# Will this change to a Trainium2 kernel pass its check?

The kernel runs 3 model parts in a row (starcoder3, gmlpb, pe) on the 8 cores of one Trainium2 chip. It is written with Tile and Bass and kept as a source tree under src/, which a build step joins into one file. The check builds it, runs it in the instruction-level simulator with the race detector on, and compares the outputs with a reference. The source before the change passes.

## The change

~~~diff
--- a/src/star/order.py
+++ b/src/star/order.py
@@ -58,11 +58,11 @@
             qkv.scale_bias(s)
         if k == 16:
             s.m["tables"] = rope.tables(s, s.raw_tables, s.m["tables_raw"], 5, 64, True, s.wide, s.turn_ring, (s.cos, s.sin))
+            first.gain(s, 1, (s.pool, s.dve, s.act, s.pool, s.dve, s.act, s.pool, s.dve))
+            qkv.send_kv(s, 0, *next(qkv.block(s, 0, None, B(3))), B(3))
     out.load(s)
     up.load(s, 0, 20)
     s.m["rows_gone"] = [(s.dve, s.dve.n), (s.pe, s.pe.n)]
-    first.gain(s, 1, (s.pool, s.dve, s.act, s.pool, s.dve, s.act, s.pool, s.dve))
-    qkv.send_kv(s, 0, *next(qkv.block(s, 0, None, B(3))), B(3))
     s.m["h_free"] = s.exchange.signal("h_free", [s.m["acc", 0, 2]])
     s.preload(ACT.Exp)
     for j in range(3):
@@ -71,21 +71,19 @@
     accs = B(0, 1)
     s.score_ring, s.flip_ring, s.mix_ring = B(2, 3, 4), B(5, 6), B(7)
     qkv.send_kv(s, 1, *next(qkv.block(s, 1, None, accs)), accs)
-    for part in qkv.block(s, 1, 0, accs):
-        pass
-    qkv.evacuate(s, 1, 0, *part, accs)
-    qkv.rotate(s, 1, 0, s.flip_ring)
     s.sp.wait(s.m["kv_all", 1])
     down.load_bias(s)
     up.load(s, 20, 24)
     gplan.load_win(s, 0, 1, (0,))
-    qkv.receive_kv(s, 0)
-    qkv.rotate(s, 0, None, s.flip_ring)
-    qkv.turn_v(s, (0, 1, 2), s.flip_ring)
     units = _units(s)
-    for j in (1, 2):
-        for part in qkv.block(s, 1, j, accs):
-            next(units)
+    for j in range(3):
+        for third, part in enumerate(qkv.block(s, 1, j, accs)):
+            if (j, third) == (0, 0):
+                qkv.receive_kv(s, 0)
+                qkv.rotate(s, 0, None, s.flip_ring)
+                qkv.turn_v(s, (0, 1, 2), s.flip_ring)
+            else:
+                next(units)
         qkv.evacuate(s, 1, j, *part, accs)
         warm.keep(s, 3, accs.ids[accs.n % 2])
         qkv.rotate(s, 1, j, s.flip_ring)
@@ -115,7 +113,7 @@
 def back(s):
     B = s.banks.ring
     wo = B(0, 1)
-    for _ in range(5):
+    for _ in range(3):
         next(s.attention)
         warm.keep(s, 2, 1)
     for t in range(5):
~~~

## Review

The change moves first.gain and the send_kv of row block 0 in src/star/order.py and shortens a loop in back. What do the first 80 lines of src/star/order.py show about the order in front?

~~~text
$ cat -n src/star/order.py | sed -n '1,80p'
1	from src.common import consts, fold, rope, vectors, warm
2	from src.common.clock import Count
3	from src.common.kit import ACT
4	from src.gmlp import plan as gplan
5	from src.gmlp import enter, pos
6	from src.pe import plan as eplan
7	from src.star import attend, down, first, norm2, out, qkv, up
8	from src.star.config import N
9	def front(s):
10	    B = s.banks.ring
11	    s.m["eps"] = s.dve.mark(s.dve.e.memset(s.eps, 1e-5))
12	    first.load_first(s)
13	    _small_loads(s)
14	    s.preload(ACT.Sqrt)
15	    vectors.load(s)
16	    consts.build(s)
17	    fold.build(s)
18	    s.m["half"] = s.pool.mark(s.pool.e.memset(s.half, -0.5))
19	    s.turn_ring, s.unsettled = B(5, 6, 7), None
20	    first.stats(s, 0)
21	    first.sum_on_act(s, 2)
22	    first.normalise(s, 0)
23	    first.stats(s, 1)
24	    first.squares_on_act(s, 2)
25	    wide, A, D = B(4, 5, 6, 7, 0, 1, 2, 3), s.act, s.dve
26	    first.turn(s, 0, wide)
27	    warm.keep(s, 8, 1)
28	    first.load_rest(s)
29	    first.normalise(s, 1)
30	    first.turn(s, 1, wide)
31	    warm.keep(s, 8, 2)
32	    first.copy(s, 0, (D, D, D))
33	    first.copy(s, 1, (A, None, None))
34	    first.stats_from_sums(s, 2)
35	    first.normalise(s, 2)
36	    first.copy(s, 1, (None, A, A))
37	    first.turn(s, 2, wide)
38	    first.copy(s, 2, (A, D, D))
39	    warm.keep(s, 4, 3)
40	    qkv.own_weights(s)
41	    first.widen_gain(s)
42	    first.gain(s, 0, (s.pool, s.pool, s.pool, s.act))
43	    accs = [B(j).take(s.pe) for j in range(3)]
44	    for k in range(24):
45	        qkv.chunk(s, 0, k, accs)
46	        if k == 0:
47	            first.stats(s, 3)
48	        if k == 7:
49	            first.normalise(s, 3)
50	            first.turn(s, 3, s.turn_ring)
51	            first.copy(s, 3, (A, A, A))
52	            first.stats(s, 4)
53	        if k == 14:
54	            first.normalise(s, 4)
55	            first.turn(s, 4, s.turn_ring)
56	            first.copy(s, 4, (A, A, A))
57	            vectors.turn(s, s.turn_ring)
58	            qkv.scale_bias(s)
59	        if k == 16:
60	            s.m["tables"] = rope.tables(s, s.raw_tables, s.m["tables_raw"], 5, 64, True, s.wide, s.turn_ring, (s.cos, s.sin))
61	    out.load(s)
62	    up.load(s, 0, 20)
63	    s.m["rows_gone"] = [(s.dve, s.dve.n), (s.pe, s.pe.n)]
64	    first.gain(s, 1, (s.pool, s.dve, s.act, s.pool, s.dve, s.act, s.pool, s.dve))
65	    qkv.send_kv(s, 0, *next(qkv.block(s, 0, None, B(3))), B(3))
66	    s.m["h_free"] = s.exchange.signal("h_free", [s.m["acc", 0, 2]])
67	    s.preload(ACT.Exp)
68	    for j in range(3):
69	        qkv.evacuate(s, 0, j, *accs[j], B(j))
70	        qkv.rotate(s, 0, j, s.turn_ring)
71	    accs = B(0, 1)
72	    s.score_ring, s.flip_ring, s.mix_ring = B(2, 3, 4), B(5, 6), B(7)
73	    qkv.send_kv(s, 1, *next(qkv.block(s, 1, None, accs)), accs)
74	    for part in qkv.block(s, 1, 0, accs):
75	        pass
76	    qkv.evacuate(s, 1, 0, *part, accs)
77	    qkv.rotate(s, 1, 0, s.flip_ring)
78	    s.sp.wait(s.m["kv_all", 1])
79	    down.load_bias(s)
80	    up.load(s, 20, 24)
~~~

Lines 1 to 80 showed that the moved calls land between chunk 16 and chunk 17, while accs holds banks 0 to 2. What does the rest of src/star/order.py show about units, attention steps and back?

~~~text
$ cat -n src/star/order.py | sed -n '80,159p'
80	    up.load(s, 20, 24)
81	    gplan.load_win(s, 0, 1, (0,))
82	    qkv.receive_kv(s, 0)
83	    qkv.rotate(s, 0, None, s.flip_ring)
84	    qkv.turn_v(s, (0, 1, 2), s.flip_ring)
85	    units = _units(s)
86	    for j in (1, 2):
87	        for part in qkv.block(s, 1, j, accs):
88	            next(units)
89	        qkv.evacuate(s, 1, j, *part, accs)
90	        warm.keep(s, 3, accs.ids[accs.n % 2])
91	        qkv.rotate(s, 1, j, s.flip_ring)
92	    qkv.receive_kv(s, 1)
93	    qkv.rotate(s, 1, None, s.flip_ring)
94	    qkv.turn_v(s, (3, 4), s.flip_ring)
95	    s.attention = units
96	def _small_loads(s):
97	    raw = Count(s.tc, "tables_raw")
98	    for t, n in ((s.ga, "g_a"), (s.ba, "b_a")):
99	        raw.add(s.act.e.dma_start(out=t, in_=s.ins[N + n].rearrange("(p k) -> p k", p=128)), 16)
100	    for t, n in zip(s.raw_tables, ("cos", "sin")):
101	        s.m["tables_raw"] = raw.add(s.act.e.dma_start(out=t, in_=s.ins[N + n].rearrange("(p t) w -> p t w", p=128)), 16)
102	def _units(s):
103	    for u in range(18):
104	        if u < 15:
105	            attend.scores(s, u, s.score_ring)
106	            attend.start(s, u, s.score_ring)
107	        if u >= 3 and u % 3 == 2:
108	            attend.product(s, (u - 5) // 3, s.mix_ring)
109	            attend.send(s, (u - 5) // 3)
110	        if 1 <= u < 16:
111	            attend.finish(s, u - 1)
112	        if 2 <= u < 17:
113	            attend.turn(s, u - 2, s.flip_ring)
114	        yield
115	def back(s):
116	    B = s.banks.ring
117	    wo = B(0, 1)
118	    for _ in range(5):
119	        next(s.attention)
120	        warm.keep(s, 2, 1)
121	    for t in range(5):
122	        out.add_bias(s, t)
123	        for third, _ in enumerate(out.tile(s, t, wo)):
124	            next(s.attention, None)
125	            if t in (2, 3) and third == 1:
126	                norm2.turn(s, t - 2, s.flip_ring)
127	        norm2.send_stats(s, t)
128	        if t in (1, 2):
129	            norm2.normalise(s, t - 1)
130	            down.add_bias(s, t - 1)
131	    s.preload(ACT.Gelu_apprx_tanh)
132	    s.m["attention_over"] = [(s.pe, s.pe.n), (s.dve, s.dve.n), (s.act, s.act.n), (s.pool, s.pool.n), *s.m["mix_read"]]
133	    ring = B(2, 3, 4)
134	    s.down_ring = B(5, 6, 7)
135	    norm2.normalise(s, 2)
136	    for m in range(6):
137	        _whole(s, up.block(s, 0, m, ring))
138	        if m % 2:
139	            t = 2 + m // 2
140	            norm2.turn(s, t, s.flip_ring)
141	            down.add_bias(s, t)
142	            if t < 4:
143	                norm2.normalise(s, t + 1)
144	    down.send_residual(s)
145	    for m in range(6):
146	        _whole(s, up.block(s, 1, m, ring))
147	        if m == 0:
148	            up0_over = [(s.pe, s.pe.n)]
149	    s.sp.wait(s.m["h2", 4], *s.m["attention_over"], *(s.m["acc", 1, j] for j in range(3)), s.m["vT", 1], s.m["kv_read", 1])
150	    down.load(s, 0)
151	    gplan.load_wpos0(s, up0_over)
152	    gplan.load_wout(s, 0, 0)
153	    gplan.load_gains(s, 0)
154	    gplan.load_wout(s, 0, 1)
155	    gplan.load_win(s, 0, 1, (2,))
156	    gplan.load_rows(s, [(s.pe, s.pe.n)])
157	    gplan.load_win(s, 0, 0)
158	    down.load(s, 1)
159	    eplan.load_early(s, [(s.act, s.act.n)])
~~~

Of the moved calls, send_kv and block are qkv functions; first.gain belongs to first. What do the first 80 lines of src/star/qkv.py show about chunk, block, send_kv and receive_kv, and the banks and tiles they take?

~~~text
$ cat -n src/star/qkv.py | sed -n '1,80p'
1	from src.common import rope
2	from src.common.banks import half
3	from src.common.clock import Ring
4	from src.common.kit import ALU, ACT
5	from src.common.plan import region
6	from src.common.vectors import col
7	from src.star.config import N, SCALE, T, PASSES
8	def place(s):
9	    g = s.g
10	    s.q, s.k, s.vT, s.v = (g.take(n, sh) for n, sh in (("q", [128, 3, T]), ("k", [128, T]), ("vT", [128, T]), ("v", [128, 5, 128])))
11	    at = g.at_ - g.first
12	    s.rope_s = Ring([g.take(f"rope_s{i}", [128, 384]) for i in range(4)])
13	    s.rope_a, s.rope_b = (Ring([g.take(f"rope_{n}{i}", [128, 384]) for i in range(2)]) for n in "ab")
14	    s.x2s = region(s, "G", at).take("x2s", [80, 8, 384])
15	    c = region(s, "B", 18432)
16	    s.wkv_own = c.take("wkv_own", [128, 24, 64])
17	    s.kv_own = [c.take(f"kv_own{p}", [64, n]) for p, (_, n) in enumerate(PASSES)]
18	    s.kv_all = [c.take(f"kv_all{p}", [128, 2, n]) for p, (_, n) in enumerate(PASSES)]
19	def own_weights(s):
20	    s.dve.wait(*s.m["wkv"])
21	    for i, w in enumerate((s.wk, s.wv)):
22	        s.m["wkv_own"] = s.dve.mark(s.dve.e.tensor_copy(s.wkv_own[:, :, 32 * i : 32 * i + 32], w))
23	def _kv(s, p, k, ps):
24	    n = PASSES[p][1] // 2
25	    for h in range(2):
26	        last = s.pe.e.matmul(ps[64 * h : 64 * h + 64, :n], lhsT=s.wkv_own[:, k], rhs=s.hT[p][:, k, h * n : (h + 1) * n], start=k == 0, stop=k == 23)
27	    return last
28	def chunk(s, p, k, accs):
29	    pe = s.pe
30	    pe.wait(s.m["h", p][k], s.m["wq"][k])
31	    n = PASSES[p][1]
32	    for j in range(3):
33	        last = pe.e.matmul(accs[j][1][:, :n], lhsT=s.wq[:, k, j * 128 : (j + 1) * 128], rhs=s.hT[p][:, k], start=k == 0, stop=k == 23)
34	        if k == 23:
35	            s.m["acc", p, j] = pe.mark(last)
36	def block(s, p, j, ring):
37	    pe = s.pe
38	    n = PASSES[p][1]
39	    i, ps = ring.take(pe)
40	    pe.wait(s.m["wkv_own"])
41	    for k in range(24):
42	        pe.wait(s.m["h", p][k])
43	        if j is None:
44	            last = _kv(s, p, k, ps)
45	        else:
46	            last = pe.e.matmul(ps[:, :n], lhsT=s.wq[:, k, j * 128 : (j + 1) * 128], rhs=s.hT[p][:, k], start=k == 0, stop=k == 23)
47	        if j is not None and k % 8 == 7 and k < 23:
48	            yield
49	    s.m[("kv", p) if j is None else ("acc", p, j)] = pe.mark(last)
50	    yield i, ps
51	def send_kv(s, p, i, ps, ring):
52	    n = PASSES[p][1] // 2
53	    s.dve.wait(s.m["kv", p])
54	    for h in range(2):
55	        mark = s.dve.mark(s.dve.e.tensor_copy(s.kv_own[p][:, h * n : (h + 1) * n], ps[64 * h : 64 * h + 64, :n]))
56	    ring.give(i, mark)
57	    def parts_of(rank):
58	        to = slice(32 * (rank % 4), 32 * (rank % 4) + 32)
59	        return [(s.kv_all[p][to, v], s.kv_own[p][32 * v : 32 * v + 32, :]) for v in range(2)]
60	    s.m["kv_all", p] = s.exchange.to_group(f"kv{p}", parts_of, [mark])
61	    s.m["kv_read", p] = s.exchange.read
62	def receive_kv(s, p):
63	    act, (t0, n) = s.act, PASSES[p]
64	    act.wait(s.m["kv_all", p], s.m["vec"])
65	    slot, k = s.rope_s.take(act)
66	    mark = act.mark(act.e.activation(k[:, :n], s.kv_all[p][:, 0], ACT.Identity, bias=col(s, N + "b_k"), scale=1.0))
67	    s.m["raw_qk", p, None] = (slot, k, mark)
68	    s.m["vT", p] = act.mark(act.e.activation(s.vT[:, t0 : t0 + n], s.kv_all[p][:, 1], ACT.Identity, bias=col(s, N + "b_v"), scale=1.0))
69	def evacuate(s, p, j, i, ps, ring):
70	    n, act = PASSES[p][1], s.act
71	    act.wait(s.m["acc", p, j], s.m["vec"])
72	    slot, q = s.rope_s.take(act)
73	    mark = act.mark(act.e.activation(q[:, :n], ps[:, :n], ACT.Identity, bias=s.bq_scaled[:, j : j + 1], scale=SCALE))
74	    ring.give(i, mark)
75	    s.m["raw_qk", p, j] = (slot, q, mark)
76	def rotate(s, p, j, ring):
77	    slot, q, mark = s.m["raw_qk", p, j]
78	    t0, n = PASSES[p]
79	    out = s.k[:, t0 : t0 + n] if j is None else s.q[:, j, t0 : t0 + n]
80	    turned = rope.apply(s, s.c["rot_half"], s.m["rot_half"], q[:, :n], mark, s.cos[:, t0 : t0 + n], s.sin[:, t0 : t0 + n], s.m["tables"], out, ring, [s.rope_a, s.rope_b])
~~~

src/star/qkv.py lines 8 to 18 place kv_own and kv_all in region B at 18432, and lines 36 to 61 give block and send_kv. Hazards: earlier contents of region B and peers writing kv_all early, hT[1] and its gain, rows_gone, engine order, bank 3, and score or q order. src/star/order.py line 64 calls first.gain and line 28 first.load_rest. What do the first 80 lines of src/star/first.py show about tile placement and the marks they set?

~~~text
$ cat -n src/star/first.py | sed -n '1,80p'
1	from src.common.banks import half
2	from src.common.clock import Ring
3	from src.common.kit import F32, ALU, ACT
4	from src.common.plan import region
5	from src.star.config import N, TILES, D
6	def place(s):
7	    f, b, d = region(s, "F"), region(s, "B"), region(s, "D")
8	    s.x = Ring([f.take(f"xin{i}", [128, D]) for i in range(4)])
9	    s.wq = b.take("wq", [128, 24, 384])
10	    s.wk, s.wv = s.early.take("wk", [128, 24, 32]), s.early.take("wv", [128, 24, 32])
11	    s.hT = (d.take("hTa", [128, 24, 384]), d.take("hTb", [128, 24, 256]))
12	    s.ln_junk = region(s, "D", 18432).take("ln_junk", [128, D])
13	    s.gab = s.early.take("gab", [128, 2, 24], F32)
14	    s.ln_small = s.early.take("ln_small", [128, TILES, 44], F32)
15	def load_first(s):
16	    s.m["x"], s.m["wq"] = {}, []
17	    for t in range(3):
18	        _load_x(s, t)
19	    by_partition = lambda n: s.ins[N + n].rearrange("(p k) n -> p k n", p=128)
20	    s.m["wkv"] = [s.stream.load(t, by_partition(n)) for t, n in ((s.wk, "w_k"), (s.wv, "w_v"))]
21	    _load_wq(s, 0)
22	def load_rest(s):
23	    _load_x(s, 3)
24	    _load_wq(s, 1)
25	    _load_x(s, 4)
26	    _load_wq(s, 2)
27	    _load_wq(s, 3)
28	def _load_wq(s, g):
29	    k = slice(6 * g, 6 * g + 6)
30	    s.m["wq"] += [s.stream.load(s.wq[:, k], s.ins[N + "w_q"].rearrange("(p k) n -> p k n", p=128)[:, k])] * 6
31	def _load_x(s, t):
32	    i, slot, free = s.x.open()
33	    cuts = (0, D // 2, D) if t == 0 else (0, D)
34	    src = s.ins[N + "x"][t * 128 : (t + 1) * 128, :]
35	    s.m["x"][t] = (i, slot, [s.stream.load(slot[:, a:b], src[:, a:b], free) for a, b in zip(cuts, cuts[1:])])
36	def stats(s, t):
37	    dve, act, (_, x, loaded), sm = s.dve, s.act, s.m["x"][t], s.ln_small[:, t]
38	    for k in range(6):
39	        dve.wait(loaded[-1] if k > 2 else loaded[0])
40	        last = dve.e.bn_stats(sm[:, 6 * k : 6 * k + 6], x[:, k * 512 : (k + 1) * 512])
41	    dve.wait(dve.mark(last))
42	    mv = dve.mark(dve.e.bn_aggr(sm[:, 36:38], sm[:, 0:36].rearrange("p (a b) -> p a b", b=6)))
43	    act.wait(mv, s.m["eps"])
44	    s.m["ln_sd", t] = act.mark(act.e.activation(sm[:, 38:39], sm[:, 37:38], ACT.Sqrt, bias=s.eps, scale=1.0))
45	def sum_on_act(s, t):
46	    act, (_, x, loaded), sm = s.act, s.m["x"][t], s.ln_small[:, t]
47	    act.wait(*loaded)
48	    s.m["ln_sum"] = act.mark(act.e.activation(s.ln_junk, x, ACT.Copy, accum_out=sm[:, 40:41]))
49	def squares_on_act(s, t):
50	    act, (_, x, _), sm = s.act, s.m["x"][t], s.ln_small[:, t]
51	    act.wait(s.m["ln_sum"])
52	    s.m["ln_sums"] = act.mark(act.e.activation(s.ln_junk, x, ACT.Square, accum_out=sm[:, 41:42]))
53	def stats_from_sums(s, t):
54	    dve, act, sm = s.dve, s.act, s.ln_small[:, t]
55	    dve.wait(s.m["ln_sums"])
56	    dve.wait(dve.mark(dve.e.tensor_scalar(sm[:, 36:38], sm[:, 40:42], 1.0 / D, None, ALU.mult)))
57	    dve.wait(dve.mark(dve.e.scalar_tensor_tensor(sm[:, 42:43], sm[:, 36:37], sm[:, 36:37], sm[:, 37:38], ALU.mult, ALU.subtract)))
58	    act.wait(dve.mark(dve.e.tensor_scalar(sm[:, 42:43], sm[:, 42:43], 0.0, None, ALU.min)))
59	    s.m["ln_sd", t] = act.mark(act.e.activation(sm[:, 38:39], sm[:, 42:43], ACT.Sqrt, bias=s.eps, scale=-1.0))
60	def normalise(s, t):
61	    dve, (i, x, _), sm = s.dve, s.m["x"][t], s.ln_small[:, t]
62	    dve.wait(s.m["ln_sd", t])
63	    dve.wait(dve.mark(dve.e.reciprocal(sm[:, 39:40], sm[:, 38:39])))
64	    for piece in range(3):
65	        c = x[:, piece * 1024 : (piece + 1) * 1024]
66	        s.m["xn", t] = dve.mark(dve.e.tensor_scalar(c, c, sm[:, 36:37], sm[:, 39:40], ALU.subtract, ALU.mult))
67	def turn(s, t, ring):
68	    i, x, _ = s.m["x"][t]
69	    x, s.m["turned", t] = x.rearrange("p (q k) -> p k q", k=24), []
70	    for piece in range(3):
71	        b, ps = ring.take(s.pe)
72	        s.pe.wait(s.m["xn", t], s.m["ident"])
73	        for k in range(8):
74	            last = s.pe.e.transpose(half(ps)[:, k * 128 : (k + 1) * 128], x[:, piece * 8 + k], s.c["ident"])
75	        s.m["turned", t].append((ring, b, ps, s.pe.mark(last)))
76	    s.x.give(i, s.m["turned", t][-1][3])
77	def copy(s, t, clocks):
78	    p, c = (0, t) if t < 3 else (1, t - 3)
79	    for piece, (ring, b, ps, done) in enumerate(s.m["turned", t]):
80	        clock = clocks[piece]
~~~

Region B, placed in src/star/qkv.py line 15, may hold other tiles. Which lines of src/ ask for a region, and at which offset?

~~~text
$ grep -rnE 'region\(|PASSES =|^T =|T, |REGIONS' src
src/pe/config.py:2:T, D, TILES = 384, 1024, 3
src/pe/mlp.py:3:from src.pe.config import T, TILES
src/pe/plan.py:5:from src.pe.config import N, T, D, TILES
src/pe/plan.py:7:    f, a, c, d, e = region(s, "F"), region(s, "A", 21504), region(s, "C", 6144), region(s, "D"), region(s, "E")
src/pe/plan.py:9:    early = region(s, "A", 27648)
src/pe/plan.py:14:    under = lambda x, name, shape, dtype=F32: region(s, "F", x).take(name, shape, dtype)
src/pe/plan.py:15:    s.etmp = Ring([region(s, "A", 21504 + 3072 * i).take(f"etmp{i}", [128, 2, T], F32) for i in range(2)])
src/pe/plan.py:16:    s.ehT, s.eh2, s.elm = a.take("ehT", [128, 8, T]), a.take("eh2", [128, 8, T]), a.take("elm", [128, D])
src/pe/plan.py:30:    s.ejunk = region(s, "F", 24 * 1024 + 1792).take("ejunk", [128, 128])
src/pe/plan.py:32:    s.ebd = region(s, "E", 18432).take("ebd", [48, D])
src/pe/plan.py:33:    s.ebo = region(s, "F", 24 * 1024 + 1536).take("ebo", [128, 128])
src/pe/plan.py:34:    s.all2 = [s.nc.dram_tensor(f"all2_{h}", [T, 512], s.y2.dtype) for h in range(2)]
src/pe/plan.py:36:    g = region(s, "G", 2304, 4864)
src/pe/plan.py:39:    q = region(s, "G", s.xown_byte, s.xown_byte + 4096)
src/pe/plan.py:40:    r = region(s, "G", s.xown_byte + 8192, s.q_byte)
src/pe/attend.py:2:from src.pe.config import HEAD, T, TILES, UNITS
src/pe/attend.py:12:    s.m["estarted", u] = softmax.start(s, b, ps, T, mark, ring, s.e_soft)
src/pe/attend.py:20:    i, pT, credit = s.epT_now
src/pe/attend.py:25:    slot, pT, _ = s.epT_now
src/pe/qkv.py:5:from src.pe.config import N, SCALE, T, TILES
src/pe/qkv.py:22:        s.m["evT"] = dve.mark(dve.e.tensor_scalar(s.evT, ps[:, :T], bias, None, ALU.add))
src/pe/out.py:4:from src.pe.config import N, T, D, TILES
src/schedule.py:29:    g = s.g = region(s, "G")
src/schedule.py:37:    early = s.early = region(s, "B", 28 * 1024)
src/common/kit.py:3:ALU, ACT, AX = mybir.AluOpType, mybir.ActivationFunctionType, mybir.AxisListType
src/common/plan.py:12:def region(s, span, first=0, last=None):
src/common/softmax.py:3:from src.common.kit import F32, ALU, ACT, AX
src/gmlp/plan.py:5:    s.win = [region(s, x).take(f"win{b}", [128, 2, 4, 1536]) for b, x in enumerate("EF")]
src/gmlp/plan.py:7:    s.wout = [[region(s, *x).take(f"wout{b}_{h}", [128, 6, 512]) for h, x in enumerate(p)] for b, p in enumerate(places)]
src/gmlp/plan.py:8:    d = region(s, "D")
src/gmlp/plan.py:13:    old = region(s, "G", s.xown_byte)
src/gmlp/plan.py:20:    s.gpT = region(s, "D", over).take("gpT", [128, 12, 64])
src/star/down.py:7:    b = region(s, "B")
src/star/down.py:9:    s.bd = region(s, "E", 24576).take("bd", [128, 384])
src/star/down.py:10:    s.part = [region(s, "C").take("part0", [128, TILES, 512])]
src/star/down.py:11:    s.part += [region(s, "A", 5120 * (j % SLOTS)).take(f"part{j}", [128, TILES, 512]) for j in range(1, 6)]
src/star/down.py:12:    s.got = [region(s, "G", s.xown_byte + 4096).take("got0", [128, TILES, 512])]
src/star/down.py:13:    s.got += [region(s, x, at).take(f"got{j}", [128, TILES, 512]) for j, x, at in ((1, "B", 0), (2, "B", 6144), (3, "D", 24576), (4, "B", 12288), (5, "D", 14336))]
src/star/down.py:14:    s.y0 = region(s, "C").take("y0", [80, D])
src/star/first.py:7:    f, b, d = region(s, "F"), region(s, "B"), region(s, "D")
(59 lines in all)
~~~

The lines so far showed wq at offset 0 of region B and early at 28*1024. What do the remaining lines of src/star/first.py show about copy and gain?

~~~text
$ cat -n src/star/first.py | sed -n '77,125p'
77	def copy(s, t, clocks):
78	    p, c = (0, t) if t < 3 else (1, t - 3)
79	    for piece, (ring, b, ps, done) in enumerate(s.m["turned", t]):
80	        clock = clocks[piece]
81	        if clock is None:
82	            continue
83	        clock.wait(done, s.m["ln_sums"] if p else None)
84	        out = s.hT[p][:, piece * 8 : piece * 8 + 8, c * 128 : (c + 1) * 128]
85	        src = half(ps).rearrange("p (k t) -> p k t", k=8)
86	        s.m["raw", p, piece, c] = clock.mark(clock.e.copy(out, src) if clock is s.act else clock.e.tensor_copy(out, src))
87	        ring.give(b, s.m["raw", p, piece, c])
88	def widen_gain(s):
89	    s.dve.wait(s.m["tables_raw"])
90	    for i, t in enumerate((s.ga, s.ba)):
91	        s.m["gab"] = s.dve.mark(s.dve.e.tensor_copy(s.gab[:, i], t))
92	def gain(s, p, turns):
93	    s.m["h", p] = []
94	    for k in range(24):
95	        e = turns[k % len(turns)]
96	        e.wait(s.m["gab"], *(s.m["raw", p, k // 8, c] for c in range((3, 2)[p])))
97	        h, g, b = s.hT[p][:, k], s.gab[:, 0, k : k + 1], s.gab[:, 1, k : k + 1]
98	        ins = e.e.activation(h, h, ACT.Identity, bias=b, scale=g) if e is s.act else e.e.tensor_scalar(h, h, g, b, ALU.mult, ALU.add)
99	        s.m["h", p].append(e.mark(ins))
~~~

Which tiles and rings do scores, start, finish, turn, product and send use in src/star/attend.py?

~~~text
$ cat -n src/star/attend.py | sed -n '1,75p'
1	from src.common import softmax
2	from src.common.clock import Ring
3	from src.common.plan import region
4	from src.star.config import TILES
5	UNITS = [(t, h) for t in range(TILES) for h in range(3)]
6	def place(s):
7	    f = region(s, "F")
8	    s.soft = softmax.rings(f, "sm", 512)
9	    s.pT = Ring([f.take(f"pT{i}", [128, 4, 3, 128]) for i in range(2)])
10	    s.mix = [f.take(f"mix{t}", [128, 3, 128]) for t in range(TILES)]
11	    d = region(s, "D")
12	    s.mixall = [d.take(f"mixall{t}", [128, 8, 3, 128]) for t in range(TILES)]
13	    s.m["mix_read"] = []
14	def span(t):
15	    first = 0 if t < 4 else 1
16	    return first, t + 1 - first
17	def scores(s, u, ring):
18	    t, h = UNITS[u]
19	    r0, nb = span(t)
20	    n, pe = nb * 128, s.pe
21	    b, ps = ring.take(pe)
22	    need = [s.m["qk", p, j] for p in range(1 if t < 3 else 2) for j in (None, h)]
23	    pe.wait(*need, s.m["diag"], s.m["edge"], s.m["ident"])
24	    pe.e.matmul(ps[:, :n], lhsT=s.q[:, h, t * 128 : (t + 1) * 128], rhs=s.k[:, r0 * 128 : r0 * 128 + n], start=True, stop=False)
25	    if t >= 3:
26	        pe.e.matmul(ps[:, :128], lhsT=s.c["ident"], rhs=s.c["edge"], start=False, stop=False)
27	    last = pe.e.matmul(ps[:, n - 128 : n], lhsT=s.c["ident"], rhs=s.c["diag"], start=False, stop=True)
28	    s.m["s", u] = (b, ps, n, pe.mark(last))
29	def start(s, u, ring):
30	    b, ps, n, mark = s.m["s", u]
31	    if u == 0:
32	        for e in (s.dve, s.act):
33	            e.wait(s.m["rows_gone"])
34	    s.m["started", u] = softmax.start(s, b, ps, n, mark, ring, s.soft)
35	def finish(s, u):
36	    s.m["p", u] = softmax.finish(s, s.m["started", u], s.soft)
37	def turn(s, u, ring):
38	    t, h = UNITS[u]
39	    clock = s.act
40	    if h == 0:
41	        s.pT_now, s.m["pT"] = s.pT.open(), []
42	    i, pT, credit = s.pT_now
43	    clock.wait(*credit)
44	    nb = span(t)[1]
45	    s.m["pT"].append(softmax.turn(s, *s.m["p", u], nb, pT[:, :nb, h], ring, clock, s.soft))
46	def product(s, t, ring):
47	    r0, nb = span(t)
48	    pe = s.pe
49	    slot, pT, _ = s.pT_now
50	    b, ps = ring.take(pe)
51	    pe.wait(*s.m["pT"], *(s.m["v", r0 + k] for k in range(nb)))
52	    for k in range(nb):
53	        last = pe.e.matmul(ps[:, :384], lhsT=s.v[:, r0 + k], rhs=pT[:, k], start=k == 0, stop=k == nb - 1)
54	    done = pe.mark(last)
55	    s.pT.give(slot, done)
56	    s.dve.wait(done)
57	    mark = s.dve.mark(s.dve.e.tensor_copy(s.mix[t], ps[:, :384].rearrange("p (h t) -> p h t", h=3)))
58	    ring.give(b, mark)
59	    s.m["mix", t] = mark
60	def send(s, t):
61	    s.m["mixall", t] = s.exchange.gather(f"mix{t}", s.mixall[t], s.mix[t], "R p h t -> S p R h t", [s.m["mix", t], s.m["h_free"]])
62	    s.m["mix_read"].append(s.exchange.read)
~~~

src/schedule.py places g at line 29 and early at line 37. Which other tiles does it set, and in which order are the phases placed?

~~~text
$ cat -n src/schedule.py | sed -n '1,80p'
1	from contextlib import ExitStack
2	from src.common import consts, vectors
3	from src.common.banks import Banks
4	from src.common.kit import F32
5	from src.common.plan import region
6	from src.common.state import State
7	from src.gmlp import order as gmlp
8	from src.gmlp import plan as gplan
9	from src.pe import order as pe
10	from src.pe import plan as eplan
11	from src.star import attend, down, first, norm2, out, qkv, up
12	from src.star import order as star
13	def run(tc, ins, outs):
14	    with ExitStack() as stack:
15	        s = State(tc, ins, stack)
16	        s.banks = Banks(s.arena)
17	        s.pid = {n: e.partition_id() for n, e in (("pool", tc.nc.gpsimd), ("dve", tc.nc.vector))}
18	        place(s)
19	        done = {}
20	        with tc.tile_critical(name="all", done=done):
21	            star.front(s)
22	            star.back(s)
23	            gmlp.run(s)
24	            pe.run(s)
25	            finish(s, done)
26	        with tc.If(s.pid["sp"] == 0):
27	            store(tc.nc, s, outs)
28	def place(s):
29	    g = s.g = region(s, "G")
30	    consts.place(s, g)
31	    vectors.place(s, g)
32	    s.cos, s.sin = g.take("cos", [128, 640]), g.take("sin", [128, 640])
33	    small = g.take("small", [128, 8], F32)
34	    s.sink, s.eps, s.half, s.bq_scaled = small[:, 0:1], small[:, 1:2], small[:, 2:5], small[:, 5:8]
35	    s.comb = g.take("comb", [128, 144])
36	    s.ga, s.ba = g.take("ga", [128, 24]), g.take("ba", [128, 24])
37	    early = s.early = region(s, "B", 28 * 1024)
38	    s.wide = [early.take(f"wide{i}", [128, 5, 128]) for i in range(2)]
39	    s.raw_tables = [early.take(n + "_raw", [128, 5, 64]) for n in ("cos", "sin")]
40	    first.place(s)
41	    out.place(s)
42	    norm2.place(s)
43	    s.q_byte = g.at_ - g.first
44	    qkv.place(s)
45	    up.place(s)
46	    attend.place(s)
47	    down.place(s)
48	    gplan.place(s)
49	    eplan.place(s)
50	def finish(s, done):
51	    s.pool.wait(*s.exchange.last)
52	    s.pool.mark(s.pool.e.nop())
53	    shown = {"out1": s.out1[:, :]}
54	    for name, tensors in (("all0", s.all0), ("all2", s.all2)):
55	        shown |= {(name, i): t[:, :] for i, t in enumerate(tensors)}
56	    late = {("all0", 1): s.m["emixall"], ("all0", 2): s.m["eh2"], ("all0", 3): s.m["eh2"]}
57	    for key, t in shown.items():
58	        for count, n in filter(None, (s.m[key], late.get(key))):
59	            done.setdefault((count.sem, n), []).append(t)
60	    rest = [t[:] for t in s.arena.placed]
61	    for e in (s.pe, s.act, s.dve, s.pool):
62	        done[e.sem, e.n] = []
63	    done[s.act.sem, s.act.n] = rest + [b[:] for b in s.arena.banks]
64	def store(nc, s, outs):
65	    for j in range(6):
66	        nc.sync.dma_start(out=outs[0][:, j * 512 : (j + 1) * 512], in_=s.all0[j][:, :])
67	        if j == 0:
68	            nc.sync.dma_start(out=outs[1], in_=s.out1[:, :])
69	    for h in range(2):
70	        nc.sync.dma_start(out=outs[2][:, 512 * h : 512 * h + 512], in_=s.all2[h][:, :])
~~~

src/star/attend.py lines 11 to 12 lay mixall over region D where first.py line 11 put hTa and hTb, and send waits on h_free, set for pass 0. New hazard: mix0 is now sent before block (1, 2) ends. Which waits and yields does src/star/out.py have?

~~~text
$ cat -n src/star/out.py | sed -n '1,70p'
1	from concourse import bass
2	from src.common.kit import ALU, ACT, rows
3	from src.common.plan import region
4	from src.star.config import N, TILES
5	def place(s):
6	    c, g = region(s, "C"), s.g
7	    s.wo = c.take("wo", [128, 24, 384])
8	    s.xown_byte = g.at_ - g.first
9	    s.xown = g.take("xown", [128, TILES, 384])
10	    s.x2 = g.take("x2", [128, TILES, 384])
11	    tail = region(s, "F", 24 * 1024)
12	    s.bo = tail.take("bo", [128, 384])
13	    s.junk = tail.take("junk", [128, 384])
14	def load(s):
15	    pid = s.pid["sp"] = s.nc.sync.partition_id()
16	    st, x = s.stream, s.ins[N + "x"].rearrange("(t p) n -> p t n", p=128)
17	    s.m["xown"] = st.load(s.xown, x[:, :, bass.ds(pid * 384, 384)])
18	    s.m["bo"] = st.load(s.bo, s.ins[N + "b_o"].partition_broadcast(128))
19	    s.m["wo"] = st.slices(s.wo, rows(s.ins[N + "w_o"]), 12)
20	def add_bias(s, t):
21	    s.dve.wait(s.m["xown"], s.m["bo"])
22	    s.m["xown", t] = s.dve.mark(s.dve.e.tensor_tensor(s.xown[:, t], s.xown[:, t], s.bo, ALU.add))
23	def tile(s, t, ring):
24	    pe, dve, act = s.pe, s.dve, s.act
25	    b, ps = ring.take(pe)
26	    pe.wait(s.m["mixall", t])
27	    for k in range(24):
28	        pe.wait(s.m["wo"][k])
29	        last = pe.e.matmul(ps[:, :384], lhsT=s.mixall[t][:, k // 3, k % 3], rhs=s.wo[:, k], start=k == 0, stop=k == 23)
30	        if k % 8 == 7 and k < 23:
31	            yield
32	    done = pe.mark(last)
33	    st = s.norm_st[:, t]
34	    dve.wait(done, s.m["xown", t])
35	    x2 = dve.mark(dve.e.scalar_tensor_tensor(s.x2[:, t], ps[:, :384], 1.0, s.xown[:, t], ALU.mult, ALU.add, accum_out=st[:, 0:1]))
36	    ring.give(b, x2)
37	    act.wait(x2, s.m.get(("x2", t - 1)))
38	    s.m["x2", t] = act.mark(act.e.activation(s.junk, s.x2[:, t], ACT.Square, accum_out=st[:, 1:2]))
39	    yield
~~~

out.py line 26 makes PE wait on mixall t before the first yield. Unit 14 thus follows the wait on mixall 1. Which remote writes does src/star/norm2.py send, and where do they land?

~~~text
$ cat -n src/star/norm2.py | sed -n '1,80p'
1	from src.common import norm
2	from src.common.banks import half
3	from src.common.clock import Ring
4	from src.common.kit import F32, ALU
5	from src.common.plan import region
6	from src.common.vectors import col
7	from src.star.config import N, TILES, D
8	def place(s):
9	    t = region(s, "G", 2304, 2304 + 2560)
10	    s.norm_st = t.take("norm_st", [128, TILES, 2], F32)
11	    s.norm_got = [t.take(f"norm_got{i}", [128, 8, 2], F32) for i in range(TILES)]
12	    s.norm_c = [t.take(f"norm_c{i}", [128, 7], F32) for i in range(TILES)]
13	    s.hn = Ring([t.take(f"hn{i}", [128, 384]) for i in range(2)])
14	    s.hown = [s.g.take(f"hown{i}", [128, 3, 128]) for i in range(TILES)]
15	    s.h2 = region(s, "D").take("h2", [128, TILES, 8, 3, 128])
16	def send_stats(s, t):
17	    s.m["stats", t] = s.exchange.gather(f"st{t}", s.norm_got[t], s.norm_st[:, t], "R p t -> S p R t", [s.m["x2", t]])
18	def normalise(s, t):
19	    dve, c = s.dve, s.norm_c[t]
20	    norm.finish1(s, s.norm_got[t], c, D, s.m["stats", t])
21	    slot, hn = s.hn.take(dve)
22	    mark = dve.mark(dve.e.tensor_scalar(hn, s.x2[:, t], c[:, 0:1], c[:, 3:4], ALU.subtract, ALU.mult))
23	    s.m["hn", t] = (slot, hn, mark)
24	def turn(s, t, ring):
25	    pe = s.pe
26	    slot, hn, mark = s.m["hn", t]
27	    b, ps = ring.take(pe)
28	    pe.wait(mark)
29	    for m in range(3):
30	        last = pe.e.transpose(half(ps)[:, m * 128 : (m + 1) * 128], hn[:, m * 128 : (m + 1) * 128], s.c["ident"])
31	    done = pe.mark(last)
32	    s.hn.give(slot, done)
33	    s.dve.wait(done)
34	    for m in range(3):
35	        mark = s.dve.mark(s.dve.e.tensor_scalar(s.hown[t][:, m], half(ps)[:, m * 128 : (m + 1) * 128], col(s, N + "g_m", m), col(s, N + "b_m", m), ALU.mult, ALU.add))
36	    ring.give(b, mark)
37	    s.m["h2", t] = s.exchange.gather(f"h{t}", s.h2[:, t], s.hown[t], "R p h t -> S p R h t", [mark])
38	    s.m["h_read"] = [*s.m.get("h_read", []), s.exchange.read]
~~~

norm2.py lines 9 to 11 put norm_got in G, behind norm_st at 2304, where cos may lie; st0 follows mixall 0. Which lines of src/common/consts.py size the tiles that schedule.py places before cos?

~~~text
$ grep -rnE 'take|def |for |place' src/common/consts.py
3:def fill(s, t, value, *cuts):
6:    for op, fill_, base, pattern, mult in cuts:
10:def place(s, region):
11:    s.c = {n: region.take(n, [128, 128]) for n in ("ident", "ones", "diag", "edge", "rot_half", "rot_pair")}
12:def build(s):
20:def build_late(s):
24:    for e, sign in ((0, -1.0), (1, 1.0)):
~~~

src/schedule.py line 31 places vectors in G ahead of cos. Which lines of src/common/vectors.py take bytes there, and how large are they?

~~~text
$ grep -rnE . src/common/vectors.py
1:from src.common.clock import Count
2:from src.common.kit import BF, F32
3:TABLE = [
4:    ("starcoder3_b_q", 3), ("starcoder3_b_k", 1), ("starcoder3_b_v", 1),
5:    ("starcoder3_g_m", 3), ("starcoder3_b_m", 3), ("starcoder3_b_up", 6),
6:    ("gmlpb_g_a0", 4), ("gmlpb_b_a0", 4), ("gmlpb_g_a1", 4), ("gmlpb_b_a1", 4), ("gmlpb_b_pos0", 4), ("gmlpb_b_pos1", 4),
7:    ("pe_g_a", 8), ("pe_b_a", 8), ("pe_b_q", 1), ("pe_b_k", 1), ("pe_b_v", 1), ("pe_g_m", 8), ("pe_b_m", 8), ("pe_b_up", 4),
8:]
9:def place(s, region):
10:    s.vec_rows = region.take("vec_rows", [128, 128])
11:    s.vec_cols = region.take("vec_cols", [128, 128], F32)
12:def load(s):
13:    s.vec_at, r0 = {}, 0
14:    count = Count(s.tc, "vec_rows")
15:    for name, r in TABLE:
16:        v = s.ins[name].flatten() if len(s.ins[name].shape) > 1 else s.ins[name]
17:        mark = count.add(s.sp.e.dma_start(out=s.vec_rows[r0 : r0 + r, :], in_=v.rearrange("(r c) -> r c", c=128)), 16)
18:        s.vec_at[name] = r0
19:        r0 += r
20:    s.vec_n = r0
21:    s.m["vec_rows"] = mark
22:def turn(s, ring):
23:    n = s.vec_n
24:    i, bank = ring.take(s.pe)
25:    s.pe.wait(s.m["vec_rows"], s.m["ident"])
26:    ps = bank.bitcast(BF)[:, :n]
27:    done = s.pe.mark(s.pe.e.transpose(ps, s.vec_rows[:n, :], s.c["ident"][:n, :n]))
28:    s.dve.wait(done)
29:    mark = s.dve.mark(s.dve.e.tensor_copy(s.vec_cols[:, :n], ps))
30:    ring.give(i, mark)
31:    s.m["vec"] = mark
32:def col(s, name, k=0):
33:    c = s.vec_at[name] + k
34:    return s.vec_cols[:, c : c + 1]
~~~

The G tiles ahead of cos sum to 6*256 + 256 + 512 = 2304 bytes, so norm_got, which follows norm_st there, covers only cos columns below 192, all of pass 0. Does the changed kernel pass the check?

## Verdict

1. The change sends kv0 after chunk 16, starts the units inside block (1, 0), and runs 8+3 units before the out tiles instead of 6+5.
2. Bank 3 is apart from accs, which hold banks 0-2. gain(1) waits on raw marks set at k 7 and 14. chunk 17 follows kv0 on PE, whose inputs are issued earlier; no cycle was found.
3. kv tiles occupy B 18432-25344, between wq and early at 28672. h_free still follows all hTa reads.
4. Of q and k, the scores of units up to 8 need pass 0 alone (attend.py 22).
5. Main risk: mix0 (unit 5) used to follow all of block (1, 2); it now leaves with two thirds unread. mixall0-2 fill 18432 bytes, exactly hTa, covered by h_free. mixall3 lies on hTb: its product is unit 14, after tile 0 (units 11-13) and after PE waits on mixall1 (out.py 26). mix1 is unit 8, in back, after every hTb read, on every core.
6. st0 also depends on mix0: norm_got covers only cos columns below 192, last read by rotate(0, None) before the mix0 copy.
7. rows_gone only grows later. No hazard fires.

Forecast: passes.

## The check

~~~text
tile_stack_starcoder3_gmlpb_pe.py: 40 modules, 1898 lines
Relative error of output 0 in the simulator: 5.431e-03
Relative error of output 1 in the simulator: 8.131e-03
Relative error of output 2 in the simulator: 9.059e-03
1 passed
~~~

## What the pass rests on

The check printed 1 passed. The passing run does not show why the early mix0 is harmless. Does mix3 still have an order against the peers' hTb reads when unit 14 moves from tile 1 to tile 0, behind the wait on mixall0 alone?

Three units in back put unit 14, which sends mix3, inside tile 1, behind PE's wait on mixall1. Mix1 leaves a core only after block (1, 2), so it proves that the core's hTb reads are over. With six units there, unit 14 runs inside tile 0, behind mixall0 only. Mix0 leaves with chunks 8 to 23 of block (1, 2) unread, and mixall3 covers the first 6144 bytes of hTb, chunks 0 to 11 at 512 bytes each. The remote write to chunks 8 to 11 should then be unordered with the peers' matmuls.

~~~diff
--- a/src/star/order.py
+++ b/src/star/order.py
@@ -113,7 +113,7 @@
 def back(s):
     B = s.banks.ring
     wo = B(0, 1)
-    for _ in range(3):
+    for _ in range(6):
         next(s.attention)
         warm.keep(s, 2, 1)
     for t in range(5):
~~~

A data race: the race detector likely names the remote write of mix3 into mixall3 against the PE reads of hTb in block (1, 2) on another core; no deadlock is expected.

~~~text
tile_stack_starcoder3_gmlpb_pe.py: 40 modules, 1898 lines
E   concourse.bass_interp.WorkerRaceCondition: Worker process crashed during simulation: 1 (exit code 1), 2 (exit code 1), 4 (exit code 1), 5 (exit code 1), 6 (exit code 1), 7 (exit code 1), 8 (exit code 1)
E   Worker 1 raised bass_rust.RaceCondition: Multi-core race on timed_kernel/mixall3_192: prior op issued by core 0, current op issued by core 5 (detected on core 0)
E   WRITE(timed_kernel/mixall3_192) without proper synchronization with prior op READ(timed_kernel/hTb_124) which is core 0 PE instruction #409, but this WRITE is only synchronized with core 0 PE instructions through #406.
E   Prior Instruction I-11503 :  PE Matmult out=[dt.float32@bank1_set:[[512, 128], [1, 256]]] in=[dt.bfloat16@timed_kernel/hTb_124_set+2048:[[6144, 128], [1, 256]], dt.bfloat16@timed_kernel/wq_120_set+3328:[[9216, 128], [1, 128]]] start_tensor_calc=False stop_tensor_calc=False tile_size=(128, 128) tile_position=(0, 0)  layer=timed_kernel
E   Current Instruction I-11751 :  PL RemoteDMABroadcastHostgenTriggerAnt wait:S[dve]>=132 out=[dt.bfloat16@timed_kernel/mixall3_192_set:[[3072, 128], [1, 3072]]] in=[dt.bfloat16@timed_kernel/mix3_187_set:[[384, 128], [1, 384]]] contiguous_bytes=768 remote_sem=136 remote_sem_name=x_mix3 local_sem_update=SyncUpdate(sync_type='semaphore', id=122, ant_name='sent6', update_mode='sem-add-imm', update_value=16, update_reg=None) src_stride_d=0 src_stride_i=262144 src_stride_j=0 dst_stride_s=768 dst_stride_i=262144 dst_stride_j=0 dim_i=128 dim_j=1 dst_shared=False cce=0 cce_dtype=0 replica_group_size=8 port_peer_only=False  layer=timed_kernel
E   Prior READ AP: PhysicalAccessPattern(ap=[[6144, 128], [1, 256]], offset=2048, dtype=dt.bfloat16, dynamic_ap_info=None, memref='timed_kernel/hTb_124', memsetref='timed_kernel/hTb_124_set', shape_register=None, bass_ap=None)
E   Current WRITE AP: PhysicalAccessPattern(ap=[[3072, 128], [1, 384]], offset=1920, dtype=dt.bfloat16, dynamic_ap_info=None, memref='timed_kernel/mixall3_192', memsetref='timed_kernel/mixall3_192_set', shape_register=None, bass_ap=None)
E   Shadow view of prior READ:470
E   Shadow view of current WRITE:913
E   Prior Instruction Traceback:
E     File "test_sim_stack_starcoder3_gmlpb_pe.py", line 1161, in test_tile_stack_starcoder3_gmlpb_pe
E       _rtest()
E     File "test_sim_stack_starcoder3_gmlpb_pe.py", line 867, in test_tile_stack_starcoder3_gmlpb_pe
E       _ret = tile_stack_starcoder3_gmlpb_pe_kernel(tc, ins, outs)
E     File "src/main.py:16, in tile_stack_starcoder3_gmlpb_pe_kernel
E       schedule__run(tc, {k: whole(v) for k, v in ins.items()}, [whole(o) for o in outs])
E     File "src/schedule.py:21, in schedule__run
E       star_order__front(s)
E     File "src/star/order.py:80, in star_order__front
E       for third, part in enumerate(star_qkv__block(s, 1, j, accs)):
E     File "src/star/qkv.py:46, in star_qkv__block
E       last = pe.e.matmul(ps[:, :n], lhsT=s.wq[:, k, j * 128 : (j + 1) * 128], rhs=s.hT[p][:, k], start=k == 0, stop=k == 23)
E   Current Instruction Traceback:
E     File "test_sim_stack_starcoder3_gmlpb_pe.py", line 1161, in test_tile_stack_starcoder3_gmlpb_pe
E       _rtest()
E     File "test_sim_stack_starcoder3_gmlpb_pe.py", line 867, in test_tile_stack_starcoder3_gmlpb_pe
E       _ret = tile_stack_starcoder3_gmlpb_pe_kernel(tc, ins, outs)
E     File "src/main.py:16, in tile_stack_starcoder3_gmlpb_pe_kernel
E       schedule__run(tc, {k: whole(v) for k, v in ins.items()}, [whole(o) for o in outs])
E     File "src/schedule.py:22, in schedule__run
E       star_order__back(s)
E     File "src/star/order.py:122, in star_order__back
E       next(s.attention, None)
E     File "src/star/order.py:107, in star_order___units
E       star_attend__send(s, (u - 5) // 3)
E     File "src/star/attend.py:61, in star_attend__send
E       s.m["mixall", t] = s.exchange.gather(f"mix{t}", s.mixall[t], s.mix[t], "R p h t -> S p R h t", [s.m["mix", t], s.m["h_free"]])
E     File "src/common/exchange.py:30, in gather
E       return self._send(name, out, in_, after, sizes, repeat=pattern)
E     File "src/common/exchange.py:19, in _send
E       self.pool.e.remote_dma_broadcast_einops(out, in_, arrived.sem, lane.sem, sizes=sizes or None, **form)
E     File "concourse/bass.py", line 830, in remote_dma_broadcast_einops
E   (The other workers' errors are in this exception's `raised`, and on stderr.)
1 failed
~~~

## Why

After the change, mix0 leaves in unit 5, when block (1, 2) in src/star/qkv.py has issued chunks 0 to 7, so its arrival no longer shows that hTb has been read. mixall3 lies on hTb. Its send, unit 14, stays in tile 1, after PE waits on mixall1 (src/star/out.py line 26), and each core's mix1 follows its block (1, 2). With three units in back the check passed; with six, unit 14 ran in tile 0, and RaceCondition named core 5's mixall3 write against core 0's chunk 8 matmul on hTb. The runs do not isolate h_free, bank 3 or norm_got. In these runs, the mixall3 write over hTb held when the sender had waited on arrivals sent after each core's last hTb read, and raced when it had waited only on earlier ones.

Read before the verdict: src/star/order.py:1-80, src/star/order.py:80-159, src/star/qkv.py:1-80, src/star/first.py:1-80, src/star/first.py:77-125, src/star/attend.py:1-75, src/schedule.py:1-80, src/star/out.py:1-70, src/star/norm2.py:1-80.
